# Will this change to a Trainium2 kernel pass its check?

The kernel runs 3 model parts in a row (pythia1b, helium, granmoe) on the 8 cores of one Trainium2 chip. It is written with Tile and Bass and kept as a source tree under src/, which a build step joins into one file. The check builds it, runs it in the instruction-level simulator with the race detector on, and compares the outputs with a reference. The source before the change passes.

## The change

~~~diff
--- a/src/granmoe/body.py
+++ b/src/granmoe/body.py
@@ -10,11 +10,10 @@
     scored = attend.scores(k, 3)
     prepare.sort_values(k, (2, 3))
     powers = attend.softmax(k, 3, scored)
-    k.hold(k.dve, sent(k, "part_a"))
-    h_finish.fold(k, 0, 4)
+    finish.residual(k, 4)
     attend.sums(k, (1, 2), powers)
     k.part_z = attend.output(k, 0, attend.mix(k, 7))
-    folded = h_finish.fold(k, 1, 5)
-    k.piece_h = rows_from_tiles(k, "own_h", "piece_h", 6, folded)
-    finish.residual(k, 3)
+    k.hold(k.dve, sent(k, "part_a"))
+    folded = [h_finish.fold(k, j, 4 + j) for j in range(2)]
+    k.piece_h = rows_from_tiles(k, "own_h", "piece_h", 6, *folded)
 
--- a/src/schedule.py
+++ b/src/schedule.py
@@ -19,10 +19,11 @@
         section.finish("w_o w_down", k.down_a_done)
         section.finish("x w_v w_q w_k h_a h_m", k.up_done)
         section.finish("w_gate", k.gate_up_done)
-        section.finish("bias_raw", k.now("pool"))
         store.rows_landed(k, section, "rows_b", "rows_b")
+        section.finish("rows_a", k.piece_a)
+    store.prompt_rows(k, 1, "rows_b")
+    with k.open("rows") as section:
         store.rows_landed(k, section, "rows_a", "rows_a")
-    store.prompt_rows(k, 1, "rows_b")
     store.prompt_rows(k, 0, "rows_a")
     with k.open("final") as section:
         store.rows_landed(k, section, "rows_h", "rows_h")
@@ -61,18 +62,17 @@
     exchange.scatter_parts(k, "part_a", "send_a", "recv_a", *k.parts_a)
 def layer_two(k):
     h_body.gate_and_up(k)
+    exchange.to_root(k, [exchange.rows_job(k, "rows_b", "piece_b", "rows_b", k.piece_b, arrival(k, "part_a"))])
     exchange.signal(k, "gated", k.gate_up_done)
     h_body.down_first(k)
-    exchange.gather(k, "x", k.a["send_x"], k.a["recv_x"], k.shared)
+    exchange.gather(k, "x", k.a["send_x"], k.a["recv_x"], k.shared, k.parts_cleared)
     h_body.down_lane(k, 0)
     exchange.scatter_lane(k, "part_h0", "send_h", 0, "recv_h0", *k.parts_h, arrival(k, "gated"))
     prepare.sort_values(k, (0, 1))
     h_body.down_lane(k, 1)
     exchange.scatter_lane(k, "part_h1", "send_h", 1, "recv_h1", *k.parts_h)
     k.piece_a = rows_from_tiles(k, "own_a", "piece_a", 3, k.folded_a)
-    rows_b = exchange.rows_job(k, "rows_b", "piece_b", "rows_b", k.piece_b, arrival(k, "part_a"))
-    rows_a = exchange.rows_job(k, "rows_a", "piece_a", "rows_a", k.piece_a)
-    exchange.to_root(k, [rows_b, rows_a])
+    exchange.to_root(k, [exchange.rows_job(k, "rows_a", "piece_a", "rows_a", k.piece_a)])
 def layer_three(k):
     g_body.decode(k)
     z = ("z", [(lambda rank: k.a["recv_z"][:, rank, :], k.a["g_part"])], (k.part_z,))
~~~

## Review

The diff reorders the calls in src/schedule.py: to_root is split, the gather of x gains k.parts_cleared, and bias_raw loses its finish. What does the whole schedule look like around these hunks, and what stands between the two to_root calls and the sections that wait for rows_a and rows_b?

~~~text
$ cat -n src/schedule.py | sed -n '1,80p'
1	from src.common import consts, exchange, store, vectors
2	from src.common.exchange import arrival
3	from src.common.fold import rows_from_tiles
4	from src.granmoe import body as g_body
5	from src.granmoe import finish as g_finish
6	from src.granmoe import load as g_load
7	from src.granmoe import prepare, project
8	from src.helium import body as h_body
9	from src.helium import load as h_load
10	from src.pythia1b import finish, load, prompt, second
11	def run(k):
12	    with k.open("constants", ends=("pool",)):
13	        consts.emit(k)
14	        prepare.constants(k)
15	    with k.open("stack") as section:
16	        layer_one(k)
17	        layer_two(k)
18	        layer_three(k)
19	        section.finish("w_o w_down", k.down_a_done)
20	        section.finish("x w_v w_q w_k h_a h_m", k.up_done)
21	        section.finish("w_gate", k.gate_up_done)
22	        section.finish("bias_raw", k.now("pool"))
23	        store.rows_landed(k, section, "rows_b", "rows_b")
24	        store.rows_landed(k, section, "rows_a", "rows_a")
25	    store.prompt_rows(k, 1, "rows_b")
26	    store.prompt_rows(k, 0, "rows_a")
27	    with k.open("final") as section:
28	        store.rows_landed(k, section, "rows_h", "rows_h")
29	        g_finish.fold(k, 1)
30	        exchange.all_sent(k)
31	    store.helium_rows(k)
32	    store.decoded(k)
33	def layer_one(k):
34	    vectors.load_gains(k)
35	    k.stream.feed(load.prompt(k))
36	    projections = load.projections(k)
37	    k.stream.feed(projections[:1], k.loaded["x0"])
38	    k.stream.feed(projections[1:2], k.loaded["x1"])
39	    k.stream.feed(projections[2:] + load.up(k))
40	    vectors.load_rest(k)
41	    k.stream.feed(load.out(k) + g_load.projections(k) + g_load.past(k, "k_past", "k_past"))
42	    prompt.front(k)
43	    prompt.projections(k)
44	    up = h_load.up_low(k) + h_load.up_high(k)
45	    k.stream.feed(h_load.gate(k) + up[:1], k.k_filled)
46	    prompt.attention_and_up(k)
47	    k.hold(k.pool, k.softmax_done)
48	    project.clear(k)
49	    prompt.down_second_half(k)
50	    exchange.scatter_parts(k, "part_b", "send_b", "recv_b", *k.parts_b)
51	    second.turn_keys(k)
52	    exchange.signal(k, "turned", k.keys_read)
53	    prepare.repeat_keys(k)
54	    second.up_first_half(k, range(second.BEFORE))
55	    k.folded_b = finish.fold_on_pe(k, 1, "recv_b", "own_b", 4, arrival(k, "part_b"))
56	    exchange.gather(k, "y", exchange.flat(k.a["own_b"]), k.a["recv_y"], *k.folded_b, arrival(k, "turned"))
57	    second.up_first_half(k, range(second.BEFORE, 8))
58	    k.stream.feed(up[1:] + h_load.down(k), arrival(k, "y"), exchange.sent(k, "y"), k.up_done)
59	    second.down_first_half(k)
60	    k.stream.feed(g_load.past(k, "v_past", "v_stage") + g_load.output(k), k.down_a_done)
61	    exchange.scatter_parts(k, "part_a", "send_a", "recv_a", *k.parts_a)
62	def layer_two(k):
63	    h_body.gate_and_up(k)
64	    exchange.signal(k, "gated", k.gate_up_done)
65	    h_body.down_first(k)
66	    exchange.gather(k, "x", k.a["send_x"], k.a["recv_x"], k.shared)
67	    h_body.down_lane(k, 0)
68	    exchange.scatter_lane(k, "part_h0", "send_h", 0, "recv_h0", *k.parts_h, arrival(k, "gated"))
69	    prepare.sort_values(k, (0, 1))
70	    h_body.down_lane(k, 1)
71	    exchange.scatter_lane(k, "part_h1", "send_h", 1, "recv_h1", *k.parts_h)
72	    k.piece_a = rows_from_tiles(k, "own_a", "piece_a", 3, k.folded_a)
73	    rows_b = exchange.rows_job(k, "rows_b", "piece_b", "rows_b", k.piece_b, arrival(k, "part_a"))
74	    rows_a = exchange.rows_job(k, "rows_a", "piece_a", "rows_a", k.piece_a)
75	    exchange.to_root(k, [rows_b, rows_a])
76	def layer_three(k):
77	    g_body.decode(k)
78	    z = ("z", [(lambda rank: k.a["recv_z"][:, rank, :], k.a["g_part"])], (k.part_z,))
79	    exchange.to_root(k, [z, exchange.rows_job(k, "rows_h", "piece_h", "rows_h", k.piece_h)])
~~~

The listing holds the old order. In the diff, rows_b leaves before the signal gated, and the stack section finishes rows_a at the mark k.piece_a while rows_a lands in a second section. How do to_root, rows_job, signal, gather, scatter_lane and arrival count semaphores, and which engine do they queue on?

~~~text
$ cat -n src/common/exchange.py | sed -n '1,80p'
1	from concourse.libnrt import PhysicalAddress
2	from concourse.replica_groups import get_dma_mask_from_physical, logical_to_physical_core_id
3	from src.common.order import Mark
4	from src.common.shapes import CORES, OWN
5	NODE_CORES, ALL_ENGINES = 128, 16
6	class Port:
7	    def __init__(self, k, name):
8	        self.arrived, self.sent = (k.tc.alloc_semaphore(f"{kind}_{name}") for kind in ("arrived", "sent"))
9	        self.total, self.own = 0, k.pool.remote_dma_broadcast_local_sem_inc
10	def _open(k, name, after):
11	    port = k.ports[name] = Port(k, name)
12	    k.hold(k.pool, *after)
13	    return port
14	def _send(k, name, out, in_, after, **pattern):
15	    port = _open(k, name, after)
16	    inst = k.pool.remote_dma_broadcast_einops(out, in_, port.arrived, port.sent, **pattern)
17	    port.total = inst.ins.remote_sem_inc()
18	def to_root(k, jobs):
19	    ports = [Port(k, name) for name, _, _ in jobs]
20	    for arm in k.pool.switch_core_id(n=NODE_CORES):
21	        rank = arm.logical % CORES
22	        root = PhysicalAddress.from_phys(logical_to_physical_core_id(arm.logical - rank))
23	        mask = get_dma_mask_from_physical(arm.pa.phys, root.phys)
24	        for port, (_, transfers, after) in zip(ports, jobs):
25	            for mark in after:
26	                k.pool.wait_ge(mark.sem, mark.value)
27	            for to, source in transfers:
28	                k.pool.remote_dma(to(rank), source, port.arrived, port.sent, root.pnc, root.rid, mask)
29	            if rank:
30	                k.pool.sem_inc(port.arrived, sum(_engines(r) for r in range(CORES)) * len(transfers))
31	            if _engines(rank) < ALL_ENGINES:
32	                k.pool.sem_inc(port.sent, (ALL_ENGINES - _engines(rank)) * len(transfers))
33	        assert mask.bit_count() == _engines(rank)
34	    for port, (name, transfers, _) in zip(ports, jobs):
35	        port.total, port.own = sum(_engines(r) for r in range(CORES)) * len(transfers), ALL_ENGINES * len(transfers)
36	        k.ports[name] = port
37	def all_sent(k):
38	    for name in k.ports:
39	        k.hold(k.pool, sent(k, name))
40	def _engines(rank):
41	    return ALL_ENGINES if rank < CORES // 2 else 8
42	def arrival(k, name):
43	    return Mark(k.ports[name].arrived, k.ports[name].total, None)
44	def sent(k, name):
45	    return Mark(k.ports[name].sent, k.ports[name].own, None)
46	def signal(k, name, *after):
47	    port = _open(k, name, after)
48	    inst = k.pool.remote_sem_update_broadcast(port.arrived, port.sent)
49	    port.total = inst.ins.remote_sem_inc()
50	def flat(ap):
51	    return ap.rearrange("p a b -> p (a b)")
52	def scatter_parts(k, name, send, recv, *after):
53	    _send(k, name, k.a[recv], flat(k.a[send]), after, rearrange="R p (S f) -> S p R f")
54	def scatter_lane(k, name, send, lane, recv, *after):
55	    tiles = k.a[send].rearrange("p (i j) t -> p j i t", j=2)[:, lane]
56	    _send(k, name, k.a[recv], tiles, after, rearrange="R p S t -> S p R t")
57	def gather(k, name, mine, every, *after):
58	    _send(k, name, every, mine, after, repeat="R p f -> S p R f")
59	def rows_job(k, name, piece, rows, *after):
60	    def half(n):
61	        return lambda rank: k.a[rows][:, n, rank * OWN : (rank + 1) * OWN]
62	    return name, [(half(n), k.a[piece][:, n, :]) for n in range(2)], after
~~~

The exchange file showed that each transfer is queued on k.pool behind its marks, and that a sender proves only its own marks, not that the root's landing bytes are free. Where are rows_a, rows_b, recv_x, piece_b, bias_raw and parts_cleared, all named by the diff, placed and used in src?

~~~text
$ grep -rnE 'rows_a|rows_b|recv_x|piece_b|bias_raw|parts_cleared|piece_a|"gated"|send_x' src
src/schedule.py:22:        section.finish("bias_raw", k.now("pool"))
src/schedule.py:23:        store.rows_landed(k, section, "rows_b", "rows_b")
src/schedule.py:24:        store.rows_landed(k, section, "rows_a", "rows_a")
src/schedule.py:25:    store.prompt_rows(k, 1, "rows_b")
src/schedule.py:26:    store.prompt_rows(k, 0, "rows_a")
src/schedule.py:64:    exchange.signal(k, "gated", k.gate_up_done)
src/schedule.py:66:    exchange.gather(k, "x", k.a["send_x"], k.a["recv_x"], k.shared)
src/schedule.py:68:    exchange.scatter_lane(k, "part_h0", "send_h", 0, "recv_h0", *k.parts_h, arrival(k, "gated"))
src/schedule.py:72:    k.piece_a = rows_from_tiles(k, "own_a", "piece_a", 3, k.folded_a)
src/schedule.py:73:    rows_b = exchange.rows_job(k, "rows_b", "piece_b", "rows_b", k.piece_b, arrival(k, "part_a"))
src/schedule.py:74:    rows_a = exchange.rows_job(k, "rows_a", "piece_a", "rows_a", k.piece_a)
src/schedule.py:75:    exchange.to_root(k, [rows_b, rows_a])
src/common/vectors.py:14:    count, raw = k.small["rest"], k.a["bias_raw"]
src/common/vectors.py:43:    raw, wide = k.a["bias_raw"], k.a["bias"]
src/common/shapes.py:9:def rows_by_block(weights, blocks, lanes=2):
src/pythia1b/plan.py:31:    ("piece_b", "act", 16896, (96, 2, OWN), BF16, "fold", "gate_up"),
src/pythia1b/plan.py:32:    ("piece_a", "act", 17920, (96, 2, OWN), BF16, "fold", "gate_up"),
src/pythia1b/plan.py:34:    ("rows_b", "w3", 0, (96, 2, 2048), BF16, "fold", "gate_up"),
src/pythia1b/plan.py:35:    ("rows_a", "w3", 8192, (96, 2, 2048), BF16, "fold", "gate_up"),
src/pythia1b/plan.py:39:    ("bias_raw", "const", 864, (P, 20), BF16, "front", "final"),
src/pythia1b/load.py:1:from src.common.shapes import P, rows_by_block
src/pythia1b/load.py:10:            loads.append((f"{name}{half}", k.a[name][:, half, :], rows_by_block(k.ins["pythia1b_" + name], 2, LANES)[:, half, :]))
src/pythia1b/load.py:13:    w = rows_by_block(k.ins["pythia1b_w_up"], 2, LANES)
src/granmoe/project.py:18:        last = k.pe.matmul(out, k.a["ident"], k.a["recv_x"][:, r, :], start=False, stop=r == CORES - 1)
src/granmoe/prepare.py:36:    k.parts_cleared = k.done("dve", k.dve.memset(k.a["recv_z"], 0.0))
src/helium/down.py:20:        k.shared = k.done(name, copy(k.a["send_x"][:, 24 * d : 24 * d + 24], out[:, FIRST:]))
src/helium/body.py:21:            k.piece_b = rows_from_tiles(k, "own_b", "piece_b", 6, *k.folded_b)
src/helium/plan.py:16:    ("send_x", "act", 69760, (P, 192), BF16, "hdown", "decode"),
src/helium/plan.py:19:    ("recv_x", "act", 46080, (P, 8, 192), BF16, "hdown", "decode"),
src/helium/load.py:1:from src.common.shapes import rows_by_block
src/helium/load.py:4:    w, loads, at = rows_by_block(k.ins["helium_" + source], 8), [], 0
~~~

The grep placed rows_b and rows_a in w3 at 0 and 8192, recv_x in act at 46080, and showed parts_cleared to be set once, at src/granmoe/prepare.py:36. What else does the plan of pythia1b place in w3 and act, and over which phases?

~~~text
$ cat -n src/pythia1b/plan.py | sed -n '1,60p'
1	from src.common.arena import BF16, F32
2	from src.common.shapes import HALF, OWN, P, T, TILES
3	BUFFERS = [
4	    ("x", "w1", 0, (P, 3, 2048), BF16, "front", "front"),
5	    ("w_v", "w1", 12288, (P, 2, 2048), BF16, "front", "qk"),
6	    ("w_q", "w1", 20480, (P, 2, 2048), BF16, "front", "qk"),
7	    ("w_k", "w1", 28672, (P, 2, 2048), BF16, "front", "qk"),
8	    ("h_a", "w1", 36864, (P, TILES, T), BF16, "front", "qk"),
9	    ("h_m", "w1", 49152, (P, TILES, T), BF16, "front", "up"),
10	    ("w_up", "w2", 0, (P, 2, 8192), BF16, "front", "up"),
11	    ("w_o", "w3", 0, (P, 2, 2048), BF16, "front", "down_a"),
12	    ("w_down", "w3", 8192, (P, 8, 2048), BF16, "front", "down_a"),
13	    ("hid", "act", 0, (P, 8, T), BF16, "attend", "down_a"),
14	    ("q_t", "act", 6144, (P, 2, T), BF16, "qk", "attend"),
15	    ("k_t", "act", 7680, (P, 2, T), BF16, "qk", "attend"),
16	    ("junk", "act", 12288, (P, 2048), BF16, "front", "front"),
17	    ("v_r", "act", 13824, (P, 3, OWN), BF16, "qk", "attend"),
18	    ("probs", "act", 11520, (P, 3, T), BF16, "attend", "attend"),
19	    ("probs_t", "act", 9216, (P, 3, T), BF16, "attend", "attend"),
20	    ("mix_t", "act", 15360, (P, 2, T), BF16, "attend", "down_a"),
21	    ("rope_tab", "act", 16896, (64, 2, T), BF16, "front", "attend"),
22	    ("rope_tmp", "act", 18432, (64, 2, T), F32, "qk", "attend"),
23	    ("send_b", "act", 21504, (P, TILES, HALF), BF16, "down_b", "fold"),
24	    ("recv_b", "act", 27648, (P, 8, 2 * HALF), BF16, "down_b", "fold"),
25	    ("send_a", "act", 6144, (P, TILES, HALF), BF16, "down_a", "gate_up"),
26	    ("recv_a", "act", 33792, (P, 8, 2 * HALF), BF16, "down_b", "gate_up"),
27	    ("own_b", "act", 12288, (P, 2, HALF), BF16, "fold", "hdown"),
28	    ("own_a", "act", 13440, (P, 2, HALF), BF16, "fold", "gate_up"),
29	    ("fold_tmp", "act", 20480, (P, HALF), F32, "fold", "gate_up"),
30	    ("recv_y", "act", 39936, (P, 8, 2 * HALF), BF16, "down_b", "decode"),
31	    ("piece_b", "act", 16896, (96, 2, OWN), BF16, "fold", "gate_up"),
32	    ("piece_a", "act", 17920, (96, 2, OWN), BF16, "fold", "gate_up"),
33	    ("x_own", "act", 66176, (96, 4, OWN), BF16, "front", "gate_up"),
34	    ("rows_b", "w3", 0, (96, 2, 2048), BF16, "fold", "gate_up"),
35	    ("rows_a", "w3", 8192, (96, 2, 2048), BF16, "fold", "gate_up"),
36	    ("gains", "const", 0, (P, 88), F32, "front", "final"),
37	    ("rows_ln", "const", 4096, (8, 1024), BF16, "front", "front"),
38	    ("rows_rms", "const", 6144, (12, OWN), BF16, "front", "front"),
39	    ("bias_raw", "const", 864, (P, 20), BF16, "front", "final"),
40	    ("bias", "const", 928, (P, 20), F32, "front", "final"),
41	    ("stats", "const", 1024, (P, 2, 4, 6), F32, "front", "front"),
42	    ("moments", "const", 1312, (P, 2, 2), F32, "front", "front"),
43	    ("norm_scale", "const", 1344, (P, 3), F32, "front", "front"),
44	    ("act_sums", "const", 1376, (P, 4), F32, "front", "front"),
45	    ("row_max", "const", 1408, (P, 3, 2), F32, "front", "attend"),
46	    ("row_sum", "const", 1440, (P, 3, 2), F32, "front", "attend"),
47	    ("trig_raw", "const", 1472, (P, 3, 2, 32), BF16, "front", "front"),
48	]
49	GAIN_A, BIAS_A, GAIN_M, BIAS_M, GAIN_H, GAIN_G = 0, 16, 32, 48, 64, 80
50	B_Q, B_K, B_V, B_UP, B_O, B_DOWN, B_OUT = 0, 2, 4, 6, 14, 16, 18
~~~

The grep placed send_x and recv_x in src/helium/plan.py in act, lines 16 and 19, with phases hdown to decode. Which tensors of helium lie in w3 at 0 to 16384 and in act around recv_x, and over which phases?

~~~text
$ cat -n src/helium/plan.py | sed -n '1,45p'
1	from src.common.arena import BF16, F32
2	from src.common.shapes import HALF, OWN, P, TILES
3	from src.helium.config import HIDDEN
4	BUFFERS = [
5	    ("w_gate", "w1", 0, (P, 8, 2 * HIDDEN), BF16, "attend", "gate_up"),
6	    ("h_up_lo", "w1", 28160, (P, 5, 2 * HIDDEN), BF16, "attend", "gate_up"),
7	    ("h_up_hi", "w1", 49152, (P, 3, 2 * HIDDEN), BF16, "down_a", "gate_up"),
8	    ("h_down", "w2", 0, (P, 7, 2048), BF16, "down_a", "hdown"),
9	    ("h_sq", "act", 21504, (P, 8, 2, HALF), BF16, "gate_up", "gate_up"),
10	    ("h_in", "act", 27648, (P, TILES, HALF), BF16, "gate_up", "gate_up"),
11	    ("h_hid", "act", 0, (P, 7, HALF), BF16, "gate_up", "hdown"),
12	    ("h_root", "act", 2688, (P, HALF), F32, "gate_up", "gate_up"),
13	    ("h_tmp0", "act", 3456, (P, 2, HALF), F32, "gate_up", "gate_up"),
14	    ("h_tmp1", "act", 68224, (P, 2, HALF), F32, "gate_up", "gate_up"),
15	    ("send_h", "act", 21504, (P, TILES, HALF), BF16, "hdown", "decode"),
16	    ("send_x", "act", 69760, (P, 192), BF16, "hdown", "decode"),
17	    ("recv_h0", "act", 27648, (P, 8, HALF), BF16, "hdown", "decode"),
18	    ("recv_h1", "act", 30720, (P, 8, HALF), BF16, "hdown", "decode"),
19	    ("recv_x", "act", 46080, (P, 8, 192), BF16, "hdown", "decode"),
20	    ("own_h", "act", 6144, (P, 2, HALF), BF16, "hdown", "decode"),
21	    ("piece_h", "act", 6912, (96, 2, OWN), BF16, "hdown", "decode"),
22	    ("rows_h", "w1", 0, (96, 2, 2048), BF16, "hdown", "final"),
23	]
~~~

The two plans showed w_o at w3 0 and w_down at w3 8192 until down_a, with rows_b and rows_a on those bytes, and recv_x at act 46080 from hdown. Recv_x may meet recv_z, which the memset behind parts_cleared writes. What does every plan line in src/granmoe place in w3, act and const, and what are the phases?

~~~text
$ grep -rnE '"(act|w3|const)", *[0-9]+|recv_z|PHASES|"hdown"[,\]]|folded|k\.shared' src/granmoe
src/granmoe/body.py:17:    folded = h_finish.fold(k, 1, 5)
src/granmoe/body.py:18:    k.piece_h = rows_from_tiles(k, "own_h", "piece_h", 6, folded)
src/granmoe/plan.py:6:    ("k_past", "act", 36864, (ROWS, SEQS, LANES * HEAD), BF16, "front", "up"),
src/granmoe/plan.py:7:    ("v_stage", "w3", 28672, (ROWS, SEQS, LANES * HEAD), BF16, "gate_up", "gate_up"),
src/granmoe/plan.py:8:    ("v_past", "w3", 16384, (NEW + 1, LANES, SEQS * HEAD), BF16, "gate_up", "decode"),
src/granmoe/plan.py:9:    ("g_wq", "act", 49152, (P, TILES, 2 * HEAD), BF16, "front", "attend"),
src/granmoe/plan.py:10:    ("g_wk", "act", 51200, (P, TILES, HEAD), BF16, "front", "attend"),
src/granmoe/plan.py:11:    ("g_wv", "act", 52224, (P, TILES, HEAD), BF16, "front", "attend"),
src/granmoe/plan.py:12:    ("f_tmp", "act", 53248, (P, 2, TILES * HEAD), F32, "front", "attend"),
src/granmoe/plan.py:14:    ("keys_t", "act", 49152, (P, PAIRS, COLUMNS), BF16, "up", "decode"),
src/granmoe/plan.py:15:    ("f_q", "act", 57984, (P, TILES, 2, 2 * HEAD), BF16, "front", "decode"),
src/granmoe/plan.py:16:    ("f_k", "act", 62080, (P, TILES, 2 * HEAD), BF16, "front", "decode"),
src/granmoe/plan.py:17:    ("f_v", "act", 64128, (P, TILES, 2 * HEAD), BF16, "front", "decode"),
src/granmoe/plan.py:18:    ("recv_z", "w1", 45056, (P, 8, 256), BF16, "hdown", "final"),
src/granmoe/plan.py:19:    ("g_trig", "const", 3264, (P, 2, 32), BF16, "front", "final"),
src/granmoe/plan.py:20:    ("parity", "const", 2816, (P, PAIRS, 2, 2), F32, "front", "final"),
src/granmoe/plan.py:21:    ("pick_new", "const", 3008, (NEW + 1, P), BF16, "front", "final"),
src/granmoe/plan.py:22:    ("g_x", "const", 3392, (P, TILES, PADDED), BF16, "up", "decode"),
src/granmoe/plan.py:33:    ("g_mix", "const", 3904, (P, 16, 2, 2), BF16, "up", "decode"),
src/granmoe/finish.py:20:        last = k.pe.matmul(out, k.a["ident"], k.a["recv_z"][:, r, :], start=r == 0, stop=r == CORES - 1)
src/granmoe/prepare.py:36:    k.parts_cleared = k.done("dve", k.dve.memset(k.a["recv_z"], 0.0))
~~~

Both src/helium/body.py and src/granmoe/prepare.py were printed by the grep of src as the setters of piece_b and parts_cleared. Where does helium body set piece_b relative to gate_and_up, and on which PSUM slots does it run?

~~~text
$ cat -n src/helium/body.py | sed -n '1,60p'
1	from src.common.exchange import arrival, sent
2	from src.common.fold import rows_from_tiles
3	from src.granmoe import prepare
4	from src.helium import down, gate_up, norm
5	from src.pythia1b import finish
6	def gate_and_up(k):
7	    k.act.preload_act_table_set("natural_log_exp_and_others")
8	    k.joined, k.squared = [None] * 7, [None, None]
9	    k.hold(k.act, arrival(k, "y"), sent(k, "part_b"))
10	    k.h_in_ready += [norm.scale_input(k, d) for d in range(4, 16)]
11	    for half in range(2):
12	        norm.squares(k, half)
13	    for f in range(7):
14	        banks = (2 * (f % 2), 2 * (f % 2) + 1)
15	        gated, upped = gate_up.product(k, "w_gate", f, banks[0]), gate_up.product(k, "h_up", f, banks[1])
16	        if f == 0:
17	            norm.root(k, 3)
18	            k.act.preload_act_table_set("silu_and_others")
19	        gate_up.join(k, f, banks, gated, upped)
20	        if f == 1:
21	            k.piece_b = rows_from_tiles(k, "own_b", "piece_b", 6, *k.folded_b)
22	    k.gate_up_done = k.now("pe")
23	def down_first(k):
24	    prepare.clear_parts(k)
25	    k.hold(k.act, sent(k, "part_b"))
26	    for d in (0, 1):
27	        down.product(k, d, 4 + d, range(6))
28	    for d in range(8):
29	        down.keep_part(k, d, 4 + d % 4, down.product(k, d, 4 + d % 4, range(6, 7) if d < 2 else range(7)), "act")
30	    opened = finish.residual(k, 0, 3)
31	    k.hold(k.dve, arrival(k, "part_a"))
32	    k.folded_a = [finish.fold_lane(k, j, "recv_a", "own_a", 3, opened) for j in range(2)][-1]
33	def down_lane(k, lane):
34	    k.hold(k.dve, sent(k, "part_b"))
35	    for n, d in enumerate(range(8 + lane, 16, 2)):
36	        down.keep_part(k, d, 4 + n % 4, down.product(k, d, 4 + n % 4, range(7)), "dve" if n % 2 else "act")
37	    k.parts_h = (k.now("act"), k.now("dve"))
~~~

Those lines showed piece_b set inside gate_and_up at src/helium/body.py:21. The grep of src/granmoe had put recv_z in w1 at 45056, away from recv_x in act; recv_x at 46080 meets k_past (36864, phases front to up). The first hunk gives residual slot 4, the same number fold takes for j=0. What stands around it in granmoe body?

~~~text
$ cat -n src/granmoe/body.py | sed -n '1,30p'
1	from src.common.exchange import sent
2	from src.common.fold import rows_from_tiles
3	from src.granmoe import attend, finish, prepare, project
4	from src.helium import finish as h_finish
5	def decode(k):
6	    k.act.preload_act_table_set("natural_log_exp_and_others")
7	    squared = project.inputs(k, 0)
8	    project.root(k, 1, squared)
9	    project.keep(k, 2, project.products(k, 2))
10	    scored = attend.scores(k, 3)
11	    prepare.sort_values(k, (2, 3))
12	    powers = attend.softmax(k, 3, scored)
13	    k.hold(k.dve, sent(k, "part_a"))
14	    h_finish.fold(k, 0, 4)
15	    attend.sums(k, (1, 2), powers)
16	    k.part_z = attend.output(k, 0, attend.mix(k, 7))
17	    folded = h_finish.fold(k, 1, 5)
18	    k.piece_h = rows_from_tiles(k, "own_h", "piece_h", 6, folded)
19	    finish.residual(k, 3)
~~~

The diff and the two body files call finish.residual, h_finish.fold, rows_from_tiles, attend.sums, mix, output and scores with bank numbers; g_finish.fold(k, 1) ends src/schedule.py:29. Which banks do the functions in src/granmoe take, where do their matmuls start or stop, and which engine reads each result?

~~~text
$ grep -rnE 'def |bank|psum|start=|k\.(dve|act|pool|pe)\.|k\.hold|k\.done|return|g_out|import' src/granmoe
src/granmoe/body.py:1:from src.common.exchange import sent
src/granmoe/body.py:2:from src.common.fold import rows_from_tiles
src/granmoe/body.py:3:from src.granmoe import attend, finish, prepare, project
src/granmoe/body.py:4:from src.helium import finish as h_finish
src/granmoe/body.py:5:def decode(k):
src/granmoe/body.py:6:    k.act.preload_act_table_set("natural_log_exp_and_others")
src/granmoe/body.py:13:    k.hold(k.dve, sent(k, "part_a"))
src/granmoe/project.py:1:from src.common.exchange import arrival
src/granmoe/project.py:2:from src.common.kit import ALU
src/granmoe/project.py:3:from src.common.norms import inverse_root
src/granmoe/project.py:4:from src.common.shapes import CORES, P
src/granmoe/project.py:5:from src.granmoe.config import PAIRS, PAST, SEQS, TILES, WIDTH
src/granmoe/project.py:6:def by_group(ap):
src/granmoe/project.py:7:    return ap.rearrange("p g (r a) -> p r a g", a=2)
src/granmoe/project.py:8:def clear(k):
src/granmoe/project.py:9:    k.pool.memset(k.a["g_x"], 0.0)
src/granmoe/project.py:10:    k.cleared = k.settle("pool", k.pool.memset(k.a["g_mix"], 0.0))
src/granmoe/project.py:11:def inputs(k, bank):
src/granmoe/project.py:12:    k.bank(bank)
src/granmoe/project.py:13:    out = k.a.f32(bank, P, TILES * SEQS)
src/granmoe/project.py:15:    k.pe.matmul(out.rearrange("p (i j t) -> p i j t", i=4, j=2), k.a["ident"], tiles, start=True, stop=False)
src/granmoe/project.py:16:    k.hold(k.pe, arrival(k, "x"))
src/granmoe/project.py:18:        last = k.pe.matmul(out, k.a["ident"], k.a["recv_x"][:, r, :], start=False, stop=r == CORES - 1)
src/granmoe/project.py:20:    k.hold(k.dve, k.done("pe", last), k.cleared)
src/granmoe/project.py:21:    k.x_ready = k.done("dve", k.dve.tensor_copy(x, out.rearrange("p (d t) -> p d t", t=SEQS)))
src/granmoe/project.py:22:    k.release(bank, k.x_ready)
src/granmoe/project.py:23:    k.hold(k.dve, k.x_ready)
src/granmoe/project.py:24:    return k.done("dve", k.dve.tensor_tensor(k.a["g_sq"], x, x, ALU.mult))
src/granmoe/project.py:25:def root(k, bank, squared):
src/granmoe/project.py:26:    k.bank(bank)
src/granmoe/project.py:27:    k.hold(k.pe, squared)
src/granmoe/project.py:28:    out = k.a.f32(bank, P, SEQS)
src/granmoe/project.py:30:        last = k.pe.matmul(out, k.a["ones"], k.a["g_sq"][:, d, :], start=d == 0, stop=d == TILES - 1)
src/granmoe/project.py:31:    k.hold(k.act, k.done("pe", last))
src/granmoe/project.py:33:    k.release(bank, rooted)
src/granmoe/project.py:34:    k.hold(k.dve, rooted)
src/granmoe/project.py:36:    k.settle("dve", k.dve.tensor_tensor(k.a["g_mask"], k.a["parity"], root, ALU.mult))
src/granmoe/project.py:37:def products(k, bank):
src/granmoe/project.py:38:    k.bank(bank)
src/granmoe/project.py:39:    k.hold(k.pe, k.x_ready)
(179 lines in all)
~~~

The diff puts residual before attend.sums with bank 4, reused by fold j=0, and the grep showed inputs waiting on PE for arrival of x before recv_x is read (src/granmoe/project.py:16-18). That file imports src.common.kit. How do bank, release, hold, done, open and section.finish work, and what does dropping bias_raw's finish do?

~~~text
$ cat -n src/common/kit.py | sed -n '1,80p'
1	from concourse import mybir
2	from src.common.order import ENGINES, Bank, Count, Section, hold
3	from src.common.stream import Stream
4	ALU = mybir.AluOpType
5	ACT = mybir.ActivationFunctionType
6	class Kit:
7	    def __init__(self, tc, arena, ins, outs):
8	        self.tc, self.nc, self.a, self.ins, self.outs = tc, tc.nc, arena, ins, outs
9	        self.pe, self.act, self.dve = tc.nc.tensor, tc.nc.scalar, tc.nc.vector
10	        self.pool, self.sp = tc.nc.gpsimd, tc.nc.sync
11	        self.counts = {name: Count(self, "count_" + name) for name in ENGINES}
12	        self.banks = [Bank(b) for b in range(8)]
13	        self.section, self.seen = None, {}
14	        self.stream = Stream(self)
15	        self.small = {name: Count(self, "small_" + name, step=16) for name in ("gains", "rest")}
16	        self.loaded, self.ports = {}, {}
17	    def all_counts(self):
18	        return [*self.counts.values(), *self.stream.slots, *self.small.values()]
19	    def open(self, name, ends=("pe", "act", "dve")):
20	        return Section(self, name, ends)
21	    def hold(self, engine, *marks):
22	        hold(self, engine, marks)
23	    def done(self, engine, inst):
24	        return self.counts[engine].mark(inst)
25	    def settle(self, engine, inst):
26	        mark = self.done(engine, inst)
27	        self.hold(getattr(self, engine), mark)
28	        return mark
29	    def now(self, engine):
30	        return self.counts[engine].now()
31	    def bank(self, number):
32	        self.hold(self.pe, *self.banks[number].free)
33	        self.banks[number].free = ()
34	    def release(self, number, *marks):
35	        self.banks[number].free += marks
~~~

Kit showed that bank makes PE wait for the marks left by release, and that open gives a Section ended by pe, act and dve by default; Section lies in src/common/order.py. What does Section do at its end, with counts and with finish?

~~~text
$ cat -n src/common/order.py | sed -n '1,80p'
1	from typing import NamedTuple
2	ENGINES = ("pe", "act", "dve", "pool", "sp")
3	class Mark(NamedTuple):
4	    sem: object
5	    value: int
6	    section: str | None
7	class Count:
8	    def __init__(self, k, name, step=1):
9	        self.k, self.sem, self.step, self.value = k, k.tc.alloc_semaphore(name), step, 0
10	    def mark(self, inst):
11	        inst.then_inc(self.sem, self.step)
12	        self.value += self.step
13	        return self.now()
14	    def now(self):
15	        return Mark(self.sem, self.value, self.k.section.name)
16	class Bank:
17	    def __init__(self, number):
18	        self.number, self.free = number, ()
19	class Section:
20	    def __init__(self, k, name, ends):
21	        self.k, self.name, self.ends, self.finished = k, name, ends, {}
22	    def finish(self, names, *marks):
23	        for name in names.split():
24	            self.finished[name] = marks
25	    def __enter__(self):
26	        k = self.k
27	        assert k.section is None
28	        k.section, k.seen = self, {}
29	        for count in k.all_counts():
30	            count.value = 0
31	        for bank in k.banks:
32	            bank.free = ()
33	        k.a.touched.clear()
34	        k.loaded.clear()
35	        self.done = {}
36	        k.tc.no_sync_barrier()
37	        self.critical = k.tc.tile_critical(name=self.name, done=self.done)
38	        self.critical.__enter__()
39	        return self
40	    def __exit__(self, kind, value, trace):
41	        k = self.k
42	        if kind is None:
43	            self.list_done()
44	        k.section = None
45	        stop = self.critical.__exit__(kind, value, trace)
46	        if kind is None:
47	            k.tc.no_sync_barrier()
48	        return stop
49	    def list_done(self):
50	        k = self.k
51	        ends = [k.counts[name].now() for name in self.ends if k.counts[name].value]
52	        lists = {(m.sem, m.value): [] for marks in self.finished.values() for m in marks}
53	        free = {f"bank{b.number}": b.free for b in k.banks}
54	        for name in sorted(k.a.touched):
55	            marks = self.finished.get(name) or free.get(name) or ends
56	            for mark in marks:
57	                assert mark.section == self.name, f"{name}: finished at a mark of section {mark.section}"
58	                lists.setdefault((mark.sem, mark.value), []).append(k.a.whole(name))
59	        for c in k.all_counts():
60	            if c.value:
61	                lists.setdefault((c.sem, c.value), [])
62	        self.done.update(lists)
63	def hold(k, engine, marks):
64	    for mark in marks:
65	        if mark is None:
66	            continue
67	        assert mark.section in (None, k.section.name), f"a mark of section {mark.section} is waited for in {k.section.name}"
68	        key = (id(engine), id(mark.sem))
69	        if k.seen.get(key, 0) < mark.value:
70	            engine.wait_ge(mark.sem, mark.value)
71	            k.seen[key] = mark.value
~~~

Order.py showed that unfinished tiles such as bias_raw fall back to the end marks of pe, act and dve, and that counts and bank lists restart per section. Open from the first hunk: what does residual in src/granmoe/finish.py read and write, does it release slot 4, and what does the final fold wait for?

~~~text
$ cat -n src/granmoe/finish.py | sed -n '1,40p'
1	from src.common.exchange import arrival
2	from src.common.kit import ALU
3	from src.pythia1b.prompt import warm
4	from src.common.shapes import CORES, P
5	from src.granmoe.config import PADDED, RESIDUAL
6	def residual(k, bank):
7	    k.bank(bank)
8	    out = k.a.bf16(bank, P, 2, 128)
9	    for i in range(4):
10	        for j in range(2):
11	            last = k.pe.transpose(out[PADDED * i : PADDED * (i + 1), j, :], k.a["g_x"][:, 2 * i + j, :], k.a["ident"])
12	    k.hold(k.dve, k.done("pe", last))
13	    k.release(bank, k.done("dve", k.dve.tensor_copy(k.a["g_rows"].rearrange("p (q j) -> p j q", j=2), out)))
14	def fold(k, bank):
15	    warm(k, 40)
16	    k.bank(bank)
17	    k.hold(k.pe, arrival(k, "z"))
18	    out = k.a.f32(bank, P, 256)
19	    for r in range(CORES):
20	        last = k.pe.matmul(out, k.a["ident"], k.a["recv_z"][:, r, :], start=r == 0, stop=r == CORES - 1)
21	    k.hold(k.dve, k.done("pe", last))
22	    k.release(bank, k.done("dve", k.dve.scalar_tensor_tensor(k.a["g_out"], out, RESIDUAL, k.a["g_rows"], ALU.mult, ALU.add)))
~~~

The last lines showed that residual calls k.bank, transposes g_x on PE, copies to g_rows on DVE and releases its slot on that copy; the final fold waits on PE for arrival of z. Still open: the place of g_rows, whose plan line was not printed, and the body of rows_landed in the new section. Does the check confirm that the moved rows transfers stay ordered?

## Verdict

1. The change sends rows_b earlier, lands rows_a in its own section, makes the gather of x wait for parts_cleared, and moves Helium's fold 0 behind part_z, where fold 1 already stood, and residual ahead of sums, into slot 4.
2. Weightiest risk: z may land in a root's recv_z before the root's DVE memset (prepare.py:36). Before, fold 0 stood ahead of part_z and likely waited for the root's part_h0, whose marks include DVE (helium/body.py:37). Now the gather holds pool for parts_cleared, and PE waits for arrival of x (project.py:16) before recv_x feeds the products. This risk is closed.
3. rows_b lands on w_o in w3. Its job still waits for arrival of part_a, which the root sends after parts_a; rows_a follows on pool. v_past starts at 16384, above both. That parts_a covers the last w_o and w_down reads is likely, not read.
4. Pool blocks on part_a before gated; each core queued part_a earlier (schedule.py:61), so no cycle appears.
5. Slot 4: residual releases it on the DVE copy (finish.py:13); k.bank makes the next user wait.
6. The hold for sent part_a still precedes the folds, as own_h over send_a needs.
7. bias_raw falls back to the end marks (order.py:55).
8. Open: g_rows' place, rows_landed in section rows. The rows_h pattern is alike but closes nothing; weighed as likely harmless.

Forecast: passes.

## The check

~~~text
tile_stack_pythia1b_helium_granmoe.py: 41 modules, 1444 lines
Relative error of output 0 in the simulator: 4.123e-03
Relative error of output 1 in the simulator: 4.886e-03
Relative error of output 2 in the simulator: 4.886e-03
1 passed
~~~

## What the pass rests on

The check passed, so the moved transfers stayed ordered in the run; it did not show where g_rows lies or what rows_landed holds. The gather's wait for parts_cleared weighs most. What does src/granmoe/prepare.py do around line 36, and does anything there make another engine wait for the memset of recv_z?

~~~text
$ cat -n src/granmoe/prepare.py | sed -n '22,60p'
22	                keys = k.a["k_past"][:, b, HEAD * lane : HEAD * (lane + 1)]
23	                half = out[HEAD * parity : HEAD * (parity + 1), g, lane, :]
24	                last = k.pe.transpose(half, keys, k.a["ident"][:ROWS, :ROWS])
25	    k.keys_read = k.done("pe", last)
26	    return k.keys_read
27	def keep_keys(k, group, bank, transposed):
28	    k.hold(k.dve, transposed)
29	    pairs = k.a["keys_t"][:, group * GROUP : (group + 1) * GROUP, :PAST]
30	    k.keys_made = k.done("dve", k.dve.tensor_copy(pairs, k.a.bf16(bank, P, GROUP, PAST)))
31	    k.release(bank, k.keys_made)
32	def repeat_keys(k):
33	    k.hold(k.pool, k.keys_made)
34	    k.keys_repeated = k.done("pool", k.pool.tensor_copy(k.a["keys_t"][:, :, PAST:], k.a["keys_t"][:, :, : COLUMNS - PAST]))
35	def clear_parts(k):
36	    k.parts_cleared = k.done("dve", k.dve.memset(k.a["recv_z"], 0.0))
37	def sort_values(k, lanes):
38	    k.hold(k.dve, k.loaded["v_stage"])
39	    if LANES - 1 in lanes:
40	        k.settle("dve", k.dve.memset(k.a["v_past"][64 : NEW + 1, LANES - 1, :], 0.0))
41	    for lane in lanes:
42	        source = k.a["v_stage"].rearrange("p b (l e) -> p l b e", l=LANES)[:, lane]
43	        k.values_made = k.done("dve", k.dve.tensor_copy(k.a["v_past"][:ROWS, lane].rearrange("p (b e) -> p b e", b=SEQS), source))
44	def _turned(k, w, out):
45	    by_cos, by_sin = (k.a["f_tmp"][:, n, :].rearrange("p (d h e) -> p d h e", d=TILES, h=2) for n in range(2))
46	    k.hold(k.dve, k.now("dve"))
47	    for n, product in enumerate((by_cos, by_sin)):
48	        trig = k.a["g_trig"][:, n, :].unsqueeze(1).unsqueeze(1).broadcast_to([P, TILES, 2, 32])
49	        yield k.done("dve", k.dve.tensor_tensor(product, w.rearrange("p d (h e) -> p d h e", h=2), trig, ALU.mult))
50	    c, s = by_cos, by_sin
51	    k.hold(k.dve, k.now("dve"))
52	    yield k.done("dve", k.dve.tensor_tensor(c[:, :, 0, :], c[:, :, 0, :], s[:, :, 1, :], ALU.subtract))
53	    yield k.done("dve", k.dve.tensor_tensor(c[:, :, 1, :], c[:, :, 1, :], s[:, :, 0, :], ALU.add))
54	    k.hold(k.dve, k.now("dve"))
55	    yield from _gained(k, k.a["f_tmp"][:, 0, :].rearrange("p (d m) -> p d m", d=TILES), out)
56	def _gained(k, w, out):
57	    gain = k.a["gains"][:, GAIN_G : GAIN_G + TILES].unsqueeze(2).broadcast_to([P, TILES, HEAD])
58	    for copy in range(2):
59	        yield k.done("dve", k.dve.tensor_tensor(out[:, :, copy * HEAD : (copy + 1) * HEAD], w, gain, ALU.mult))
60	def fold_weights(k):
~~~

Those lines showed that clear_parts only marks a DVE memset, and none of the printed lines makes another engine wait for that mark apart from the gather. Line 20 of src/helium/down.py sets k.shared, the gather's other mark. Does the path to k.shared wait for a DVE instruction after the memset, which would order x behind the clear anyway?

~~~text
$ cat -n src/helium/down.py | sed -n '1,40p'
1	from src.common.shapes import HALF, P
2	from src.helium.config import HID_TILES, tile_rows
3	FIRST = 168
4	def product(k, d, bank, hidden):
5	    i, j = divmod(d, 2)
6	    if hidden[0] == 0:
7	        k.bank(bank)
8	    out = k.a.f32(bank, P, HALF)
9	    for f in hidden:
10	        k.hold(k.pe, k.loaded[f"h_down{f // 3}"], k.joined[f])
11	        rows = tile_rows(f)
12	        cols = k.a["h_down"][:rows, f, :].rearrange("p (i q j) -> p i j q", i=8, j=2)[:, i, j, :]
13	        last = k.pe.matmul(out, cols, k.a["h_hid"][:rows, f, :], start=f == 0, stop=f == HID_TILES - 1)
14	    return k.done("pe", last)
15	def keep_part(k, d, bank, filled, name):
16	    engine, copy = (k.dve, k.dve.tensor_copy) if name == "dve" else (k.act, k.act.copy)
17	    out = k.a.f32(bank, P, HALF)
18	    k.hold(engine, filled)
19	    if d < 8:
20	        k.shared = k.done(name, copy(k.a["send_x"][:, 24 * d : 24 * d + 24], out[:, FIRST:]))
21	    kept = k.done(name, copy(k.a["send_h"][:, d, :], out))
22	    k.release(bank, kept)
23	    return kept
~~~

On the path to k.shared, down.product takes slots 4 to 7, and body.py:30 opens residual 0 with slot 3 after the products. Which lines in src/pythia1b/finish.py wait, release slots or run on DVE, so that an order between the memset and k.shared could arise?

~~~text
$ grep -rnE 'def |k\.(bank|release|hold|done|settle)|return' src/pythia1b/finish.py
6:def residual(k, half, bank):
7:    k.bank(bank)
8:    k.hold(k.pe, k.small["rest"].now())
12:    return k.done("pe", last)
13:def _open_lane(k, half, j, out, start, stop):
18:    return last
19:def fold_on_pe(k, half, recv, own, bank, *arrived):
22:        k.bank(bank + j)
24:    k.hold(k.pe, *arrived)
30:            k.hold(k.dve, added)
31:            marks.append(k.done("dve", k.dve.tensor_scalar(to, outs[j], bias, None, ALU.add)))
33:            k.hold(k.act, added)
34:            marks.append(k.done("act", k.act.activation(to, outs[j], ACT.Identity, bias=bias, scale=1.0)))
35:        k.release(bank + j, marks[-1])
36:    return marks
37:def fold_lane(k, j, recv, own, bank, opened):
40:    k.hold(k.dve, k.now("dve"))
41:    k.settle("dve", k.dve.tensor_reduce(tmp, parts, axis=mybir.AxisListType.X, op=ALU.add))
42:    k.hold(k.dve, opened)
44:    mark = k.done("dve", k.dve.scalar_tensor_tensor(k.a[own][:, j, :], out, bias, tmp, ALU.add, ALU.add))
46:        k.release(bank, mark)
47:    return mark
~~~

Which lines of src/granmoe/attend.py wait for marks or arrivals, and does any of them wait for something a root sends after its memset of recv_z, such as part_h0?

~~~text
$ grep -rnE 'def |k\.(bank|release|hold|done|settle)|return|arrival|sent' src/granmoe/attend.py
5:def rows_of(lane):
6:    return ROWS if lane < LANES - 1 else NEW + 1
7:def scores(k, bank):
8:    k.bank(bank)
9:    k.hold(k.pe, k.q_ready)
13:            k.hold(k.pe, k.key_ready)
18:    return k.done("pe", last)
19:def softmax(k, bank, scored):
21:    k.hold(k.dve, scored)
23:    k.hold(k.pool, k.done("dve", over_lanes))
24:    k.hold(k.dve, k.done("pool", k.pool.partition_all_reduce(top[:, 1, :], top[:, 0, :], P, bass_isa.ReduceOp.max)))
26:    subtracted = k.done("dve", k.dve.tensor_tensor(diff, out, every, ALU.subtract))
27:    k.release(bank, subtracted)
28:    k.hold(k.act, subtracted)
29:    return k.done("act", k.act.activation(k.a["g_p"], diff, ACT.Exp, scale=SCORE_SCALE))
30:def sums(k, banks, powers):
32:        k.bank(bank)
33:    k.hold(k.pe, powers)
38:    summed = k.done("pe", last)
39:    weighed = k.done("pe", k.pe.matmul(new, k.a["pick_new"], p[: NEW + 1, LANES - 1, :], start=True, stop=True))
41:    k.hold(k.dve, summed)
42:    k.settle("dve", k.dve.reciprocal(tmp[:, 0, :], total))
44:    k.hold(k.dve, weighed)
47:    ready = k.done("dve", both)
49:        k.release(bank, ready)
50:def mix(k, bank):
51:    k.bank(bank)
52:    k.hold(k.pe, k.values_made)
60:    k.hold(k.dve, k.done("pe", last), k.now("dve"))
61:    added = k.settle("dve", k.dve.tensor_tensor(tmp[:, 2, :], tmp[:, 1, :], out, ALU.add))
62:    k.release(bank, added)
64:    return k.done("dve", k.dve.tensor_tensor(mixed, tmp[:, 2, :], tmp[:, 0, :], ALU.mult))
65:def output(k, bank, mixed):
66:    k.bank(bank)
67:    k.hold(k.pe, mixed, *k.stream.marks("g_wo"))
74:    k.hold(k.act, k.done("pe", last))
75:    kept = k.done("act", k.act.copy(k.a["g_part"], out))
76:    k.release(bank, kept)
77:    return kept
~~~

The path to k.shared uses ACT copies of PE results, and its printed waits need no DVE instruction after the memset; attend.py prints no arrival or sent before part_z. With down.py, pythia1b/finish.py and attend.py read, the gather's wait stays the one printed link from the root's clear to another core's z. Does the race detector report the memset against z without it?

The mark k.parts_cleared in the gather of x makes each core clear recv_z before its x leaves, and PE waits for all x before the products behind part_z. Both folds now follow part_z, so the arrival of part_h0, which carried the root's DVE mark, no longer comes first. Without the mark, the root's DVE memset of recv_z and another core's z write to the same bytes have no order between them, and the race detector should stop the run with RaceCondition on recv_z.

~~~diff
--- a/src/schedule.py
+++ b/src/schedule.py
@@ -65,7 +65,7 @@
     exchange.to_root(k, [exchange.rows_job(k, "rows_b", "piece_b", "rows_b", k.piece_b, arrival(k, "part_a"))])
     exchange.signal(k, "gated", k.gate_up_done)
     h_body.down_first(k)
-    exchange.gather(k, "x", k.a["send_x"], k.a["recv_x"], k.shared, k.parts_cleared)
+    exchange.gather(k, "x", k.a["send_x"], k.a["recv_x"], k.shared)
     h_body.down_lane(k, 0)
     exchange.scatter_lane(k, "part_h0", "send_h", 0, "recv_h0", *k.parts_h, arrival(k, "gated"))
     prepare.sort_values(k, (0, 1))
~~~

Likely a data race: the race detector should name RaceCondition between the root's DVE memset of recv_z and a remote z write from another core into recv_z; the build itself should go through.

~~~text
tile_stack_pythia1b_helium_granmoe.py: 41 modules, 1444 lines
E   concourse.bass_interp.WorkerRaceCondition: Worker process crashed during simulation: 1 (exit code 1)
E   Worker 1 raised bass_rust.RaceCondition: Multi-core race on timed_kernel/recv_z_2878: prior op issued by core 0, current op issued by core 3 (detected on core 0)
E   WRITE(timed_kernel/recv_z_2878) without proper synchronization with prior op WRITE(timed_kernel/recv_z_2878) which is core 0 DVE instruction #135, but this WRITE is only synchronized with core 0 DVE instructions through #134.
E   Prior Instruction I-2879 : DVE Memset out=[dt.uint32@timed_kernel/recv_z_2878_set:[[1024, 128], [1, 1024]]] mode=Const constant=0  update:S[count_dve]++1 layer=timed_kernel
E   Current Instruction I-4123 :  PL RemoteDMAHostgenTriggerAnt wait:S[count_act]>=103 out=[dt.bfloat16@timed_kernel/recv_z_2878_set+768:[[2048, 128], [1, 256]]] in=[dt.bfloat16@timed_kernel/g_part_4019_set:[[256, 128], [1, 256]]] local_sem_update=SyncUpdate(sync_type='semaphore', id=137, ant_name='sent_z', update_mode='sem-add-imm', update_value=16, update_reg=None) dma_engine_masks=[65535] alu_ops=[0] n_srcs=[1] n_dsts=[1] dst_core_ids=[4] dst_routing_ids=[0] dst_write_sems=[136] dst_write_sem_names=['arrived_z'] src_core_ids=[256] src_read_sems=[256] src_read_sem_names=['']  layer=timed_kernel
E   Prior WRITE AP: PhysicalAccessPattern(ap=[[1024, 128], [1, 1024]], offset=0, dtype=dt.uint32, dynamic_ap_info=None, memref='timed_kernel/recv_z_2878', memsetref='timed_kernel/recv_z_2878_set', shape_register=None, bass_ap=None)
E   Current WRITE AP: PhysicalAccessPattern(ap=[[2048, 128], [1, 256]], offset=768, dtype=dt.bfloat16, dynamic_ap_info=None, memref='timed_kernel/recv_z_2878', memsetref='timed_kernel/recv_z_2878_set', shape_register=None, bass_ap=None)
E   Shadow view of prior WRITE:1494
E   Shadow view of current WRITE:2018
E   Prior Instruction Traceback:
E     File "test_sim_stack_pythia1b_helium_granmoe.py", line 1161, in test_tile_stack_pythia1b_helium_granmoe
E       _rtest()
E     File "test_sim_stack_pythia1b_helium_granmoe.py", line 867, in test_tile_stack_pythia1b_helium_granmoe
E       _ret = tile_stack_pythia1b_helium_granmoe_kernel(tc, ins, outs)
E     File "src/main.py:24, in tile_stack_pythia1b_helium_granmoe_kernel
E       schedule__run(k)
E     File "src/schedule.py:17, in schedule__run
E       schedule__layer_two(k)
E     File "src/schedule.py:67, in schedule__layer_two
E       helium_body__down_first(k)
E     File "src/helium/body.py:24, in helium_body__down_first
E       granmoe_prepare__clear_parts(k)
E     File "src/granmoe/prepare.py:36, in granmoe_prepare__clear_parts
E       k.parts_cleared = k.done("dve", k.dve.memset(k.a["recv_z"], 0.0))
E   Current Instruction Traceback:
E     File "test_sim_stack_pythia1b_helium_granmoe.py", line 1161, in test_tile_stack_pythia1b_helium_granmoe
E       _rtest()
E     File "test_sim_stack_pythia1b_helium_granmoe.py", line 867, in test_tile_stack_pythia1b_helium_granmoe
E       _ret = tile_stack_pythia1b_helium_granmoe_kernel(tc, ins, outs)
E     File "src/main.py:24, in tile_stack_pythia1b_helium_granmoe_kernel
E       schedule__run(k)
E     File "src/schedule.py:18, in schedule__run
E       schedule__layer_three(k)
E     File "src/schedule.py:79, in schedule__layer_three
E       common_exchange__to_root(k, [z, common_exchange__rows_job(k, "rows_h", "piece_h", "rows_h", k.piece_h)])
E     File "src/common/exchange.py:28, in common_exchange__to_root
E       k.pool.remote_dma(to(rank), source, port.arrived, port.sent, root.pnc, root.rid, mask)
1 failed
~~~

## Why

In the changed src/schedule.py the gather of x holds pool for k.parts_cleared, the DVE mark of the memset of recv_z in src/granmoe/prepare.py. Each core's x therefore leaves after its own clear. PE waits for the arrival of x in src/granmoe/project.py before it reads recv_x, ahead of part_z, for which the z job waits. Removing just that mark gave RaceCondition on recv_z: core 0's DVE memset against core 3's z write; with the mark, the check passed. The runs do not isolate the earlier rows_b, the separate rows section, slot 4 or the dropped bias_raw finish.

In these versions, z and the root's clear of recv_z held with Helium's fold 0 ahead of part_z or with x waiting for the clear, and raced with neither.

Read before the verdict: src/schedule.py:1-80, src/common/exchange.py:1-80, src/pythia1b/plan.py:1-60, src/helium/plan.py:1-45, src/helium/body.py:1-60, src/granmoe/body.py:1-30, src/common/kit.py:1-80, src/common/order.py:1-80, src/granmoe/finish.py:1-40.
